# Will this change to a Trainium2 kernel pass its check?

The kernel runs 4 model parts in a row (deberta, vae, musicgen, opt350) on the 8 cores of one Trainium2 chip. It is written with Tile and Bass and kept as a source tree under src/, which a build step joins into one file. The check builds it, runs it in the instruction-level simulator with the race detector on, and compares the outputs with a reference. The source before the change passes.

## The change

~~~diff
--- a/src/common/arena.py
+++ b/src/common/arena.py
@@ -2,7 +2,7 @@
 from concourse import mybir
 import concourse.bass as bass
 from src.common.kit import F32, P
-LIMIT = 206 * 1024
+LIMIT = 207 * 1024
 ALIGN = 64
 @dataclass
 class Buf:
@@ -18,23 +18,29 @@
         for d in self.shape:
             n *= d
         return -(-n // ALIGN) * ALIGN
-def plan(bufs, stages):
-    at = {s: i for i, s in enumerate(stages)}
-    placed = []
-    for b in sorted(bufs, key=lambda b: (-b.bytes() * b.copies, at[b.first])):
+def _first_fit(bufs, at):
+    placed, offsets = [], {}
+    for b in bufs:
         lo, hi, need = at[b.first], at[b.last], b.bytes() * b.copies
         assert lo <= hi, b.name
-        busy = sorted((o.offset, o.offset + o.bytes() * o.copies) for o in placed if at[o.first] <= hi and at[o.last] >= lo)
+        busy = sorted((offsets[o.name], offsets[o.name] + o.bytes() * o.copies) for o in placed if at[o.first] <= hi and at[o.last] >= lo)
         off = 0
         for s, e in busy:
             if off + need <= s:
                 break
             off = max(off, e)
-        b.offset = off
+        offsets[b.name] = off
         placed.append(b)
-    top = max(b.offset + b.bytes() * b.copies for b in placed)
+    return max(offsets[b.name] + b.bytes() * b.copies for b in bufs), offsets
+def plan(bufs, stages):
+    at = {s: i for i, s in enumerate(stages)}
+    size, span = (lambda b: b.bytes() * b.copies), (lambda b: at[b.last] - at[b.first])
+    keys = [lambda b: (-size(b), at[b.first]), lambda b: (-span(b), -size(b)), lambda b: -size(b) * (1 + span(b)), lambda b: (at[b.first], -size(b))]
+    top, offsets = min((_first_fit(sorted(bufs, key=k), at) for k in keys), key=lambda r: r[0])
     assert top <= LIMIT, f"SBUF plan needs {top} bytes of {LIMIT}"
-    return {b.name: b for b in placed}
+    for b in bufs:
+        b.offset = offsets[b.name]
+    return {b.name: b for b in bufs}
 class Arena:
     def __init__(self, tc, sb_pool, ps_pool, table):
         self.tc, self.sb_pool, self.ps_pool, self.table = tc, sb_pool, ps_pool, table
--- a/src/common/exchange.py
+++ b/src/common/exchange.py
@@ -7,6 +7,13 @@
     _broadcast(kit, dst, src, repeat=pattern)
 def scatter(kit, dst, src, pattern):
     _broadcast(kit, dst, src, rearrange=pattern)
+def gather_each(kit, parts):
+    with kit.tc.collective(replica_groups=GROUP, shared_outs=[d for d, _, _ in parts], sems=len(parts)) as cc:
+        incs = [
+            cc.remote_dma_broadcast_einops(dst, src, remote_sem=sem, repeat=pattern) for sem, (dst, src, pattern) in zip(cc.sems, parts)
+        ]
+        for sem, inc, (dst, _, _) in zip(cc.sems, incs, parts):
+            cc.wait_inc(sem, inc, acquire=[dst])
 def _broadcast(kit, dst, src, **how):
     with kit.tc.collective(replica_groups=GROUP, shared_outs=[dst], sems=1) as cc:
         (sem,) = cc.sems
--- a/src/common/norms.py
+++ b/src/common/norms.py
@@ -1,23 +1,29 @@
-from src.common.kit import ACT, ALU, BF16, P
-def columns(kit, v, vb, mean, rstd, out, gain, bias, eps, bank):
+from src.common import order
+from src.common.kit import ACT, ALU, P
+def columns(kit, v, vb, sq, mean, rstd, out, gain, bias, eps, banks):
     nc = kit.nc
     _, tiles, cols = v.shape
     size = tiles * P
-    nc.vector.tensor_copy(vb, v)
-    ps = kit.bank(bank, [P, cols], name="ln")
+    ps = kit.bank(banks[0], [P, cols], name="ln")
     for k in range(tiles):
+        nc.scalar.copy(vb[:, k, :], v[:, k, :])
         nc.tensor.matmul(ps[:], kit.ones[:], vb[:, k, :], start=k == 0, stop=k == tiles - 1)
     nc.vector.tensor_scalar_mul(mean, ps[:], 1.0 / size)
-    nc.vector.tensor_sub(v, v, mean.unsqueeze(1).to_broadcast([P, tiles, cols]))
-    nc.scalar.activation(vb, v, ACT.Square)
-    ps = kit.bank(bank, [P, cols], name="ln")
+    ps = kit.bank(banks[1], [P, cols], name="ln")
     for k in range(tiles):
-        nc.tensor.matmul(ps[:], kit.ones[:], vb[:, k, :], start=k == 0, stop=k == tiles - 1)
-    nc.scalar.activation(rstd, ps[:], ACT.Ln, bias=kit.eps[:, eps : eps + 1], scale=1.0 / size)
-    nc.scalar.activation(rstd, rstd, ACT.Exp, scale=-0.5)
+        nc.vector.tensor_sub(v[:, k, :], v[:, k, :], mean)
+        nc.scalar.activation(sq[:, k, :], v[:, k, :], ACT.Square)
+        nc.tensor.matmul(ps[:], kit.ones[:], sq[:, k, :], start=k == 0, stop=k == tiles - 1)
+    ln_exp(kit, rstd, ps[:], 1.0 / size, eps)
     for k in range(tiles):
         nc.vector.scalar_tensor_tensor(v[:, k, :], v[:, k, :], gain(k), rstd, ALU.mult, ALU.mult)
         nc.scalar.add(out[:, k, :], v[:, k, :], bias(k))
+def ln_exp(kit, out, x, scale, eps):
+    a = kit.nc.scalar
+    load = a.preload_act_table_set("natural_log_exp_and_others")
+    ln = a.activation(out, x, ACT.Ln, bias=kit.eps[:, eps : eps + 1], scale=scale)
+    order.behind(kit, ln, load, "table")
+    a.activation(out, out, ACT.Exp, scale=-0.5)
 def rows(kit, x, out, st, eps, minus_half):
     nc = kit.nc
     width = x.shape[1]
--- a/src/common/stream.py
+++ b/src/common/stream.py
@@ -12,7 +12,7 @@
     return Load(buf, lambda ins: [((slice(0, 1), slice(None)), ins[name][:].rearrange("(a c) -> a c", a=1))])
 class Stream:
     def __init__(self, kit, loads):
-        self.kit, self.todo = kit, list(loads)
+        self.kit, self.todo, self.last = kit, list(loads), None
     def issue(self, upto, gate=None):
         kit = self.kit
         keys = [l.key for l in self.todo]
@@ -22,6 +22,7 @@
             for at, src in load.parts(kit.ins):
                 dma = kit.nc.sync.dma_start(out=t[at], in_=src)
                 order.after(kit, dma, gate, "stream gate")
-                gate = None
+                order.behind(kit, dma, self.last, "stream order")
+                gate, self.last = None, dma
         self.todo = self.todo[n:]
 
--- a/src/deberta/attention.py
+++ b/src/deberta/attention.py
@@ -52,6 +52,9 @@
                 out, kit.state["d_V"][:, b, 64 * h : 64 * h + 64], self.turned[u % 2][:, b, :], start=b == 0, stop=b == KB - 1
             )
         ev.mark("pv", last)
+    def keep_warm(self, n):
+        for _ in range(n):
+            self.kit.nc.tensor.matmul(self.score[0][:, 0:512], self.kit.ones[:], self.kit.filler[:], start=True, stop=True)
     def divide(self, u):
         v, ev, st, prob = self.kit.nc.vector, self.ev, self.st[u % 4], self.prob[u % 3]
         ev.wait(v, "exp", u + 1)
@@ -94,6 +97,8 @@
             for f, u in ((self.divide, k - 2), (self.move_scores, k), (self.move_low, k - 2)):
                 at(u) and f(u)
             at(k - 3) and ends(k - 3) and self.put(k - 3)
+            if k == N + 2:
+                self.keep_warm(26)
             for f, u in ((self.exp, k - 1), (self.move_high, k - 2)):
                 at(u) and f(u)
     def tiles(self):
@@ -106,7 +111,7 @@
         }
 def run(kit):
     kit.state["d_send"] = kit.sb("d_send")
-    kit.nc.gpsimd.memset(kit.state["d_send"][64:128, :, 1, :], 0.0)
+    kit.nc.vector.memset(kit.state["d_send"][64:128, :, 1, :], 0.0)
     p, done = Pipeline(kit), {}
     with kit.tc.tile_critical(name="d_attention", done=done):
         p.run()
--- a/src/deberta/ffn.py
+++ b/src/deberta/ffn.py
@@ -3,10 +3,10 @@
 from src.common.matmul import accumulate
 from src.deberta.config import COLS, EPS, FT, KT
 from src.deberta.plan import VECS
-def layer_norm(kit, v, out, gain, bias, bank):
-    scratch = [kit.sb(n) for n in ("d_vb", "d_mean", "d_rstd")]
+def layer_norm(kit, v, out, gain, bias, banks):
+    scratch = [kit.sb(n) for n in ("d_vb", "d_sq", "d_mean", "d_rstd")]
     norms.columns(
-        kit, v[:], *(s[:] for s in scratch), out[:], lambda k: VECS.column(kit, gain, k), lambda k: VECS.column(kit, bias, k), EPS, bank
+        kit, v[:], *(s[:] for s in scratch), out[:], lambda k: VECS.column(kit, gain, k), lambda k: VECS.column(kit, bias, k), EPS, banks
     )
 def project(kit):
     nc = kit.nc
@@ -19,7 +19,7 @@
         pairs += [(wo[0:64, g, 1, 128 * f : 128 * f + 128], rhs[0:64, g, 1]) for g in range(4)]
         last = accumulate(nc, ps[:], pairs)
         nc.vector.scalar_tensor_tensor(v[:, f, :], ps[:], VECS.column(kit, "o", f), xoT[:, f, :], ALU.add, ALU.add)
-    layer_norm(kit, v, x1, "g_a", "b_a", 4)
+    layer_norm(kit, v, x1, "g_a", "b_a", (4, 5))
     kit.state["d_x1"] = x1
     return last
 def run(kit):
@@ -41,6 +41,6 @@
     v, yT = kit.sb("d_v"), kit.sb("d_yT")
     for f in range(KT):
         nc.vector.scalar_tensor_tensor(v[:, f, :], acc[f // 3][:, f % 3, :], VECS.column(kit, "down", f), x1[:, f, :], ALU.add, ALU.add)
-    layer_norm(kit, v, yT, "g_m", "b_m", 6)
+    layer_norm(kit, v, yT, "g_m", "b_m", (6, 7))
     kit.state["d_yT"] = yT
 
--- a/src/deberta/output.py
+++ b/src/deberta/output.py
@@ -1,4 +1,4 @@
-from src.common import exchange
+from src.common import exchange, order
 from src.common.kit import BF16
 from src.deberta.config import KT
 def rows(kit):
@@ -10,7 +10,8 @@
         ps = kit.bank(6, [128, 3, 128], BF16, "yT")
         for j in range(3):
             for hf in range(2):
-                nc.tensor.transpose(ps[64 * hf : 64 * hf + 64, j, :], cols[:, 3 * half + j, hf, 0:64], kit.ident[:])
+                t = nc.tensor.transpose(ps[64 * hf : 64 * hf + 64, j, :], cols[:, 3 * half + j, hf, 0:64], kit.ident[:])
+                order.behind(kit, t, kit.marks["v_mix"], "output late")
         nc.scalar.copy(y[:, at], ps[:].rearrange("p a b -> p (a b)"))
         ps = kit.bank(7, [128, 2, 3, 128], BF16, "ysT")
         for j in range(3):
--- a/src/deberta/plan.py
+++ b/src/deberta/plan.py
@@ -33,11 +33,12 @@
         Buf("d_down", (FT, D), BF16, "d_load", "d_ffn"),
         Buf("d_v", (KT, COLS), F32, "d_mix", "d_out"),
         Buf("d_vb", (KT, COLS), BF16, "d_mix", "d_out"),
+        Buf("d_sq", (KT, COLS), BF16, "d_mix", "d_out"),
         Buf("d_mean", (COLS,), F32, "d_mix", "d_out"),
         Buf("d_rstd", (COLS,), F32, "d_mix", "d_out"),
         Buf("d_x1", (KT, COLS), BF16, "d_mix", "d_out"),
         Buf("d_hid", (FT, COLS), BF16, "d_ffn", "d_ffn"),
-        Buf("d_yT", (KT, COLS), BF16, "d_ffn", "v_out"),
+        Buf("d_yT", (KT, COLS), BF16, "d_ffn", "m_self"),
         Buf("d_yn", (D,), BF16, "v_c1", "end"),
         Buf("d_ys", (2, D), BF16, "v_c1", "end"),
         Buf("d_land", (8, D), BF16, "v_c1", "end"),
--- a/src/musicgen/attention.py
+++ b/src/musicgen/attention.py
@@ -83,12 +83,12 @@
     accumulate(kit.nc, ps[:], ((hT[:, k, :], st["m_wv"][:, k, :]) for k in range(KT)))
     kit.nc.scalar.copy(v[:], ps[:])
     mixes = attend(kit, 0, qT, kT, v, st["m_mask"][:])
+    x = project(kit, 0, mixes, st["m_wo"], x, True)
     between[0]()
-    x = project(kit, 0, mixes, st["m_wo"], x, True)
     hT = norm_T(kit, 1, x, 1024, "g_c", "b_c")
     qT = kit.sb("m_qT")
     heads(kit, st["m_wcq"], hT, 2, qT, 0.125)
     mixes = attend(kit, 1, qT, st["m_ckT"], st["m_cv"], None)
+    st["m_x"] = project(kit, 1, mixes, st["m_wco"], x, False)
     between[1]()
-    st["m_x"] = project(kit, 1, mixes, st["m_wco"], x, False)
 
--- a/src/musicgen/load.py
+++ b/src/musicgen/load.py
@@ -1,3 +1,4 @@
+from src.common import order
 from src.common.consts import diagonal
 from src.common.kit import ALU, BF16
 from src.common.matmul import accumulate
@@ -19,7 +20,8 @@
     nc, mem = kit.nc, kit.state["m_mem"]
     ps = kit.bank(6, [128, MT, 128], BF16, "memT")
     for k in range(MT):
-        nc.tensor.transpose(ps[:, k, :], mem[:, 128 * k : 128 * k + 128], kit.ident[:])
+        t = nc.tensor.transpose(ps[:, k, :], mem[:, 128 * k : 128 * k + 128], kit.ident[:])
+        order.behind(kit, t, kit.marks["v_mix"], "memory late")
     memT = kit.sb("m_memT")
     nc.vector.tensor_copy(memT[:], ps[:])
     ckT, cv = kit.sb("m_ckT"), kit.sb("m_cv")
--- a/src/opt350/attention.py
+++ b/src/opt350/attention.py
@@ -55,8 +55,8 @@
 def layer_norm(kit, i, v, out, gain, bias):
     scratch = kit.sb("o_ln", copy=i)
     norms.columns(
-        kit, v[:], kit.sb("o_vb", copy=i)[:], scratch[:, 0, :], scratch[:, 1, :], out[:],
-        lambda k: VECS.column(kit, gain, k), lambda k: VECS.column(kit, bias, k), EPS, 7,
+        kit, v[:], kit.sb("o_vb", copy=i)[:], kit.sb("o_sq", copy=i)[:], scratch[:, 0, :], scratch[:, 1, :], out[:],
+        lambda k: VECS.column(kit, gain, k), lambda k: VECS.column(kit, bias, k), EPS, (6, 7),
     )
 def run(kit):
     nc, st = kit.nc, kit.state
--- a/src/opt350/load.py
+++ b/src/opt350/load.py
@@ -1,3 +1,4 @@
+from src.common import order
 from src.common.consts import diagonal
 from src.common.kit import BF16
 from src.common.stream import Load, row, tiles
@@ -27,6 +28,7 @@
     for i in range(3):
         ps = kit.bank(6 + i % 2, [128, 8, 128], BF16, "kT")
         for j in range(8):
-            nc.tensor.transpose(ps[:, j, :], K[:, 8 * i + j, :], kit.ident[:])
+            t = nc.tensor.transpose(ps[:, j, :], K[:, 8 * i + j, :], kit.ident[:])
+            order.behind(kit, t, kit.marks["m_mix0"], "keys late")
         (nc.scalar.copy if i % 2 else nc.vector.tensor_copy)(KTt[:, 8 * i : 8 * i + 8, 0:128], ps[:])
 
--- a/src/opt350/plan.py
+++ b/src/opt350/plan.py
@@ -28,6 +28,7 @@
         Buf("o_mixes", (8, B), BF16, "o_attn", "o_attn"),
         Buf("o_v", cols, F32, "o_attn", "end", copies=2),
         Buf("o_vb", cols, BF16, "o_attn", "end", copies=2),
+        Buf("o_sq", cols, BF16, "o_attn", "end", copies=2),
         Buf("o_ln", (2, B), F32, "o_attn", "end", copies=2),
         Buf("o_x1", cols, BF16, "o_attn", "end"),
         Buf("o_hf", (FT, B), F32, "o_attn", "end"),
--- a/src/vae/attention.py
+++ b/src/vae/attention.py
@@ -17,21 +17,23 @@
     sq = kit.state["v_bias"][:, 1, :]
     nc.vector.tensor_scalar_mul(sq, VECS.span(kit, "b_q", KT), SCALE)
     spread = lambda v: v.unsqueeze(2).to_broadcast([128, KT, 128])
-    kv, qT = kit.sb("v_kv"), kit.sb("v_qT")
-    out = {}
-    for i, w in enumerate(("v_wk", "v_wq")):
-        ps = kit.bank(2 + i, [128, KT, 128], name="qk")
+    kT, v, qT = kit.sb("v_kv", copy=0), kit.sb("v_kv", copy=1), kit.sb("v_qT")
+    split = lambda t: t[:].rearrange("p (k c) -> p k c", k=KT)
+    def features(w, bank):
+        ps = kit.bank(bank, [128, KT, 128], name="qk")
         for f in range(KT):
             accumulate(nc, ps[:, f, :], ((kit.state[w][:, k, 128 * f : 128 * f + 128], h[:, k, :]) for k in range(KT)))
-        out[w] = ps
+        return ps
+    ps = features("v_wk", 2)
+    nc.vector.tensor_add(split(kT), ps[:], spread(VECS.span(kit, "b_k", KT)))
     ps = kit.bank(4, [128, C], name="v")
     accumulate(nc, ps[:], ((h[:, k, :], kit.state["v_wv"][:, k, :]) for k in range(KT)))
-    nc.vector.tensor_add(kv[:, 0, :].rearrange("p (k c) -> p k c", k=KT), out["v_wk"][:], spread(VECS.span(kit, "b_k", KT)))
-    nc.scalar.copy(kv[:, 1, :], ps[:])
-    kvs = kit.sb("v_kvs")
-    exchange.gather(kit, kvs[:], kv[:], "R p i c -> S p R i c")
-    nc.vector.scalar_tensor_tensor(qT[:], out["v_wq"][:], SCALE, spread(sq), ALU.mult, ALU.add)
-    kit.state.update(v_qT=qT, v_kvs=kvs)
+    nc.scalar.copy(v[:], ps[:])
+    ks, vs = kit.sb("v_kvs", copy=0), kit.sb("v_kvs", copy=1)
+    exchange.gather_each(kit, [(ks[:], kT[:], "R p c -> S p R c"), (vs[:], v[:], "R p c -> S p R c")])
+    ps = features("v_wq", 3)
+    nc.vector.scalar_tensor_tensor(qT[:], ps[:], SCALE, spread(sq), ALU.mult, ALU.add)
+    kit.state.update(v_qT=qT, v_ks=ks, v_vs=vs)
 def turn_x2(kit):
     nc, x2 = kit.nc, kit.state["v_x2"]
     ps = kit.bank(5, [128, C], F32, "x2n")
@@ -40,10 +42,10 @@
     x2n = kit.state["v_x2n"] = kit.sb("v_x2n")
     nc.scalar.copy(x2n[:], ps[:])
 def attend(kit):
-    nc, qT, kvs = kit.nc, kit.state["v_qT"], kit.state["v_kvs"]
+    nc, qT, ks, vs = kit.nc, kit.state["v_qT"], kit.state["v_ks"], kit.state["v_vs"]
     s = kit.bank(0, [128, POS], name="s")
     for r in (0, 4):
-        last = accumulate(nc, s[:, 128 * r : 128 * r + 512], ((qT[:, f, :], kvs[:, r : r + 4, 0, 128 * f : 128 * f + 128]) for f in range(KT)))
+        last = accumulate(nc, s[:, 128 * r : 128 * r + 512], ((qT[:, f, :], ks[:, r : r + 4, 128 * f : 128 * f + 128]) for f in range(KT)))
     kit.mark("v_kvs", last)
     prob, st = kit.sb("v_P"), kit.sb("v_st")
     softmax.rows(kit, s[:], prob[:], st, nc.vector)
@@ -55,7 +57,8 @@
     nc.scalar.copy(PT[:, 4:8, :], ps[:, 4:8, :])
     o = kit.bank(3, [128, KT, 128], name="mix")
     for f in range(KT):
-        accumulate(nc, o[:, f, :], ((kvs[:, r, 1, 128 * f : 128 * f + 128], PT[:, r, :]) for r in range(8)))
+        last = accumulate(nc, o[:, f, :], ((vs[:, r, 128 * f : 128 * f + 128], PT[:, r, :]) for r in range(8)))
+    kit.mark("v_mix", last)
     mixT = kit.sb("v_mixT")
     nc.vector.tensor_add(mixT[:], o[:], VECS.span(kit, "b_v", KT).unsqueeze(2).to_broadcast([128, KT, 128]))
     ps = kit.bank(4, [128, C], name="wo")
--- a/src/vae/plan.py
+++ b/src/vae/plan.py
@@ -29,8 +29,8 @@
         Buf("v_h", (KT, 128), BF16, "v_qkv", "v_qkv"),
         Buf("v_bias", (4, KT), F32, "v_c1", "v_qkv"),
         Buf("v_qT", (KT, 128), BF16, "v_qkv", "v_attn"),
-        Buf("v_kv", (2, C), BF16, "v_qkv", "v_attn"),
-        Buf("v_kvs", (8, 2, C), BF16, "v_qkv", "v_attn"),
+        Buf("v_kv", (C,), BF16, "v_qkv", "v_attn", copies=2),
+        Buf("v_kvs", (8, C), BF16, "v_qkv", "v_attn", copies=2),
         Buf("v_P", (POS,), BF16, "v_attn", "v_attn"),
         Buf("v_PT", (8, 128), BF16, "v_attn", "v_attn"),
         Buf("v_st", (4,), F32, "v_attn", "v_attn"),
~~~

## Review

The diff puts transposes behind kit.marks["v_mix"] and kit.marks["m_mix0"] and moves the end of d_yT from v_out to m_self. Where are marks set and read, and where do d_yT and the stage names appear in src/?

~~~text
$ grep -rnE 'marks|\.mark\(|d_yT|STAGES|stages|def (behind|after)|between' src
src/deberta/output.py:5:    nc, yT = kit.nc, kit.state["d_yT"]
src/deberta/plan.py:40:        Buf("d_yT", (KT, COLS), BF16, "d_ffn", "v_out"),
src/deberta/attention.py:36:        ev.mark("s", last)
src/deberta/attention.py:44:                ev.mark("t0" if b < SPLIT else "t1", last)
src/deberta/attention.py:54:        ev.mark("pv", last)
src/deberta/attention.py:58:        ev.mark("rc", v.reciprocal(st[:, 2:3], st[:, 1:2]))
src/deberta/attention.py:60:        ev.mark("nrm", v.tensor_scalar_mul(prob[:], prob[:], st[:, 2:3]))
src/deberta/attention.py:65:        ev.mark("cm", v.tensor_scalar(self.neg[u % 2][:], self.score[u % 2][:], -1.0, 3.0e38, ALU.mult, ALU.min, accum_out=low))
src/deberta/attention.py:69:        ev.mark("e0", v.tensor_copy(self.turned[u % 2][:, 0:SPLIT, :], self.t0))
src/deberta/attention.py:79:        ev.mark("oev", v.tensor_scalar_add(out, self.o[rows].rearrange("p (s c) -> p s c", c=n), bias[rows, :]))
src/deberta/attention.py:83:        ev.mark("exp", a.activation(self.prob[u % 3][:], self.neg[u % 2][:], ACT.Exp, bias=st[:, 0:1], scale=-1.0, accum_out=st[:, 1:2]))
src/deberta/attention.py:87:        ev.mark("e1", a.copy(self.turned[u % 2][:, SPLIT:, :], self.high[:]))
src/deberta/ffn.py:41:    v, yT = kit.sb("d_v"), kit.sb("d_yT")
src/deberta/ffn.py:45:    kit.state["d_yT"] = yT
src/musicgen/layer.py:6:def run(kit, between):
src/musicgen/layer.py:7:    attention.run(kit, between)
src/musicgen/attention.py:10:    kit.mark("m_in", nc.tensor.matmul(ps[:], kit.state["m_shift"][0:64, :], odd[0:64, 1, :], start=False, stop=True))
src/musicgen/attention.py:72:        kit.mark(f"m_mix{i}", accumulate(nc, ps[:], ((mixes[:, k, :], w[:, k, cols]) for k in range(KT))))
src/musicgen/attention.py:75:def run(kit, between):
src/musicgen/attention.py:86:    between[0]()
src/musicgen/attention.py:92:    between[1]()
src/vae/conv.py:13:    kit.mark(f"v_gn{i}", first)
src/vae/conv.py:42:    yT, xT = kit.state["d_yT"], kit.sb("v_xT")
src/vae/attention.py:47:    kit.mark("v_kvs", last)
src/schedule.py:6:STAGES = [
src/schedule.py:13:    bufs = consts.bufs(STAGES[0], STAGES[-1]) + d_plan.bufs() + v_plan.bufs() + m_plan.bufs() + o_plan.bufs()
src/schedule.py:14:    table = arena.plan(bufs, STAGES)
src/schedule.py:23:        kit.stream.issue("o_V", gate=kit.marks["v_kvs"])
src/schedule.py:27:        m_layer.run(kit, [lambda: between_self_and_cross(kit), lambda: v_layer.store(kit)])
src/schedule.py:36:def between_self_and_cross(kit):
src/schedule.py:38:    kit.stream.issue("o_down", gate=kit.marks["m_in"])
src/common/kit.py:18:        self._pid, self.marks = {}, {}
src/common/kit.py:24:        self.marks[name] = inst
src/common/arena.py:21:def plan(bufs, stages):
src/common/arena.py:22:    at = {s: i for i, s in enumerate(stages)}
src/common/order.py:5:def after(kit, later, earlier, why="hand order"):
src/common/order.py:8:def behind(kit, later, earlier, why="hand order"):
~~~

The grep showed marks set through kit.mark, d_yT read in src/deberta/output.py:5 and src/vae/conv.py:42, and stages listed in src/schedule.py:6. In which order do the functions emit, and at which stage do v_mix, m_mix0 and the d_yT reader fall?

~~~text
$ cat -n src/schedule.py | sed -n '1,60p'
1	from src.common import arena, consts, stream
2	from src.deberta import config as d_config, layer as d_layer, load as d_load, output as d_output, plan as d_plan
3	from src.musicgen import config as m_config, layer as m_layer, load as m_load, plan as m_plan
4	from src.opt350 import attention as o_attention, config as o_config, ffn as o_ffn, load as o_load, plan as o_plan
5	from src.vae import config as v_config, layer as v_layer, load as v_load, plan as v_plan
6	STAGES = [
7	    "d_load", "d_qkv", "d_attn", "d_mix", "d_ffn", "d_out", "v_c1", "v_c2", "v_qkv", "v_attn", "v_out",
8	    "m_self", "m_cross", "m_ffn", "o_qkv", "o_attn", "end",
9	]
10	def shard_spec():
11	    return {**d_config.SHARDS, **v_config.SHARDS, **m_config.SHARDS, **o_config.SHARDS}
12	def run(kit):
13	    bufs = consts.bufs(STAGES[0], STAGES[-1]) + d_plan.bufs() + v_plan.bufs() + m_plan.bufs() + o_plan.bufs()
14	    table = arena.plan(bufs, STAGES)
15	    sb_pool, ps_pool = arena.pools(kit.tc)
16	    with sb_pool as sb, ps_pool as ps:
17	        kit.arena = arena.Arena(kit.tc, sb, ps, table)
18	        consts.build(kit)
19	        loads = d_load.LOADS + v_load.LOADS + m_load.LOADS + o_load.LOADS
20	        kit.stream = stream.Stream(kit, loads)
21	        d_layer.run(kit, lambda: constants(kit))
22	        v_layer.run(kit)
23	        kit.stream.issue("o_V", gate=kit.marks["v_kvs"])
24	        m_layer.hand_over(kit)
25	        m_load.memory(kit)
26	        d_output.rows(kit)
27	        m_layer.run(kit, [lambda: between_self_and_cross(kit), lambda: v_layer.store(kit)])
28	        o_attention.run(kit)
29	        o_ffn.run(kit)
30	def constants(kit):
31	    for vecs in (v_plan.VECS, m_plan.VECS, o_plan.VECS):
32	        vecs.load(kit, kit.nc.gpsimd, 7)
33	    v_load.constants(kit)
34	    m_load.constants(kit)
35	    o_load.constants(kit)
36	def between_self_and_cross(kit):
37	    o_load.turn_keys(kit)
38	    kit.stream.issue("o_down", gate=kit.marks["m_in"])
39	    d_output.run(kit)
~~~

Schedule lines 22-39 show that d_output.rows follows v_layer.run and d_output.run sits in between_self_and_cross after turn_keys. Does src/deberta/output.py read d_yT only in rows, and which banks and engines does it use?

~~~text
$ cat -n src/deberta/output.py | sed -n '1,50p'
1	from src.common import exchange
2	from src.common.kit import BF16
3	from src.deberta.config import KT
4	def rows(kit):
5	    nc, yT = kit.nc, kit.state["d_yT"]
6	    cols = yT[:].rearrange("p k (hf c) -> p k hf c", hf=2)
7	    y, small = kit.sb("d_yn"), kit.sb("d_ys")
8	    for half in range(2):
9	        at = slice(384 * half, 384 * half + 384)
10	        ps = kit.bank(6, [128, 3, 128], BF16, "yT")
11	        for j in range(3):
12	            for hf in range(2):
13	                nc.tensor.transpose(ps[64 * hf : 64 * hf + 64, j, :], cols[:, 3 * half + j, hf, 0:64], kit.ident[:])
14	        nc.scalar.copy(y[:, at], ps[:].rearrange("p a b -> p (a b)"))
15	        ps = kit.bank(7, [128, 2, 3, 128], BF16, "ysT")
16	        for j in range(3):
17	            for hf in range(2):
18	                nc.tensor.transpose(ps[0:16, hf, j, :], cols[:, 3 * half + j, hf, 64:80], kit.ident[:])
19	        nc.scalar.copy(small[0:16, :, at], ps[0:16].rearrange("p h a b -> p h (a b)"))
20	    kit.state.update(d_yn=y, d_ys=small)
21	def run(kit):
22	    nc, y, small, out = kit.nc, kit.state["d_yn"], kit.state["d_ys"], kit.outs[0]
23	    land, tiny = kit.sb("d_land"), kit.sb("d_tiny")
24	    def sends(r):
25	        return [(land[:, r, :], y[:]), (tiny[16 * r : 16 * r + 16], small[0:16])]
26	    exchange.to_root(kit, [land[:], tiny[:]], sends, "y0")
27	    def store():
28	        nc.sync.dma_start(out=out[256:384, :], in_=y[:])
29	        nc.sync.dma_start(out=out[384:1280, :].rearrange("(r p) c -> p r c", p=128), in_=land[:, 1:8, :])
30	        lines = out[0:256, :].rearrange("(b hf q) c -> b q hf c", b=2, hf=2)
31	        nc.sync.dma_start(out=lines[0, 0:16], in_=small[0:16])
32	        nc.sync.dma_start(out=lines[0, 16:64], in_=tiny[16:64])
33	        nc.sync.dma_start(out=lines[1], in_=tiny[64:128])
34	    exchange.at_root(kit, store)
~~~

The same schedule lines leave open how a placed tile is bound to bytes. How do Arena and the pools in src/common/arena.py turn offsets, copies and banks into tiles?

~~~text
$ cat -n src/common/arena.py | sed -n '1,80p'
1	from dataclasses import dataclass
2	from concourse import mybir
3	import concourse.bass as bass
4	from src.common.kit import F32, P
5	LIMIT = 206 * 1024
6	ALIGN = 64
7	@dataclass
8	class Buf:
9	    name: str
10	    shape: tuple
11	    dtype: object
12	    first: str
13	    last: str
14	    copies: int = 1
15	    offset: int = -1
16	    def bytes(self):
17	        n = mybir.dt.size(self.dtype)
18	        for d in self.shape:
19	            n *= d
20	        return -(-n // ALIGN) * ALIGN
21	def plan(bufs, stages):
22	    at = {s: i for i, s in enumerate(stages)}
23	    placed = []
24	    for b in sorted(bufs, key=lambda b: (-b.bytes() * b.copies, at[b.first])):
25	        lo, hi, need = at[b.first], at[b.last], b.bytes() * b.copies
26	        assert lo <= hi, b.name
27	        busy = sorted((o.offset, o.offset + o.bytes() * o.copies) for o in placed if at[o.first] <= hi and at[o.last] >= lo)
28	        off = 0
29	        for s, e in busy:
30	            if off + need <= s:
31	                break
32	            off = max(off, e)
33	        b.offset = off
34	        placed.append(b)
35	    top = max(b.offset + b.bytes() * b.copies for b in placed)
36	    assert top <= LIMIT, f"SBUF plan needs {top} bytes of {LIMIT}"
37	    return {b.name: b for b in placed}
38	class Arena:
39	    def __init__(self, tc, sb_pool, ps_pool, table):
40	        self.tc, self.sb_pool, self.ps_pool, self.table = tc, sb_pool, ps_pool, table
41	        self.count = 0
42	    def sb(self, name, copy=0, shape=None, dtype=None):
43	        b = self.table[name]
44	        assert copy < b.copies
45	        self.count += 1
46	        return self.sb_pool.tile(
47	            [P, *(shape or b.shape)], dtype or b.dtype, name=f"{name}_{self.count}", offset=b.offset + copy * b.bytes()
48	        )
49	    def bank(self, first, shape, dtype=F32, name="ps"):
50	        self.count += 1
51	        return self.ps_pool.tile(list(shape), dtype, name=f"{name}_{self.count}", offset=first * 2048)
52	def pools(tc):
53	    return (
54	        tc.tile_pool(name="sb", bufs=1),
55	        tc.tile_pool(name="ps", bufs=1, space=bass.MemoryType.PSUM),
56	    )
~~~

Output.py lines 5-18 read d_yT in rows with banks 6 and 7; arena.py lines 42-51 place tiles at fixed offsets, and tracking is not shown there. What does the body of order.py say about behind?

~~~text
$ grep -rnE '.*' src/common/order.py
1:from concourse import mybir
2:def _dep(kit, later, earlier, kind, why):
3:    info = mybir.DependencyInfo(kind, mybir.DependencyReason.DATA)
4:    kit.tc.add_manual_dep(later.ins, earlier.ins.name, info, reason=why)
5:def after(kit, later, earlier, why="hand order"):
6:    if earlier is not None:
7:        _dep(kit, later, earlier, mybir.DependencyClass.Sync, why)
8:def behind(kit, later, earlier, why="hand order"):
9:    if earlier is not None:
10:        _dep(kit, later, earlier, mybir.DependencyClass.NoSync, why)
~~~

output.py calls exchange.to_root, and the diff replaces a call of exchange.gather with a new gather_each with one semaphore for each part. How do the existing collectives in src/common/exchange.py wait, and does gather_each differ from them?

~~~text
$ cat -n src/common/exchange.py | sed -n '1,60p'
1	from concourse import mybir
2	from concourse.replica_groups import get_cc_xor_peer_info
3	from src.common.kit import CORES
4	GROUP = [list(range(CORES))]
5	NODE = 128
6	def gather(kit, dst, src, pattern):
7	    _broadcast(kit, dst, src, repeat=pattern)
8	def scatter(kit, dst, src, pattern):
9	    _broadcast(kit, dst, src, rearrange=pattern)
10	def _broadcast(kit, dst, src, **how):
11	    with kit.tc.collective(replica_groups=GROUP, shared_outs=[dst], sems=1) as cc:
12	        (sem,) = cc.sems
13	        inc = cc.remote_dma_broadcast_einops(dst, src, remote_sem=sem, **how)
14	        cc.wait_inc(sem, inc, acquire=[dst])
15	def to_root(kit, land, sends, stream):
16	    with kit.tc.collective(replica_groups=GROUP, shared_outs=land, sems=1, stream=stream) as cc:
17	        (sem,) = cc.sems
18	        for arm in kit.tc.SwitchCoreId([mybir.EngineType.Pool], n=NODE):
19	            rank = arm.logical % CORES
20	            if rank:
21	                to = get_cc_xor_peer_info(arm.logical, rank)
22	                for dst, src in sends(rank):
23	                    cc.remote_dma(
24	                        dst, src, remote_sem=sem, pid=to.peer_pid, routing_id=to.peer_routing_id, dma_engine_mask=to.peer_dma_mask
25	                    )
26	            else:
27	                cc.wait_entry_barrier(synchronizes=[])
28	                peers = range(1, CORES)
29	                engines = [get_cc_xor_peer_info(arm.logical ^ r, r).peer_dma_mask.bit_count() for r in peers]
30	                cc.wait_inc(sem, sum(e * len(sends(r)) for e, r in zip(engines, peers)), acquire=land)
31	def at_root(kit, emit):
32	    for arm in kit.tc.SwitchCoreId([mybir.EngineType.SP], n=NODE):
33	        if arm.logical % CORES == 0:
34	            emit()
~~~

Arena.sb places copies at offset plus copy times bytes. Which MusicGen buffers and stages does src/musicgen/plan.py declare, and do those touched while d_yT or the memory transposes are pending start at m_self or before?

~~~text
$ cat -n src/musicgen/plan.py | sed -n '1,60p'
1	from src.common.arena import Buf
2	from src.common.kit import BF16, F32
3	from src.common.vectors import Pack, whole
4	from src.musicgen.config import D, FT, KT, MEM, MT
5	VECS = Pack("m_vecs", "d_load", "m_ffn", [whole(k, "musicgen_" + k, KT) for k in ("g_a", "b_a", "g_c", "b_c", "g_m", "b_m")])
6	def bufs():
7	    return VECS.bufs() + [
8	        *(Buf("m_w" + n, (KT, 128), BF16, "d_ffn", "m_self") for n in ("q", "k", "v")),
9	        Buf("m_wo", (KT, D), BF16, "d_ffn", "m_self"),
10	        Buf("m_wcq", (KT, 128), BF16, "d_ffn", "m_cross"),
11	        Buf("m_wck", (MT, 128), BF16, "d_ffn", "m_cross"),
12	        Buf("m_wcv", (MT, 128), BF16, "d_ffn", "m_cross"),
13	        Buf("m_wco", (KT, D), BF16, "d_ffn", "m_cross"),
14	        Buf("m_up", (KT, 512), BF16, "d_ffn", "m_ffn"),
15	        Buf("m_down", (FT, D), BF16, "d_ffn", "m_ffn"),
16	        Buf("m_mem", (MEM,), BF16, "d_ffn", "m_self"),
17	        Buf("m_memT", (MT, 128), BF16, "v_c1", "m_self"),
18	        Buf("m_shift", (128,), BF16, "d_load", "m_self"),
19	        Buf("m_mask", (128,), F32, "d_load", "m_self"),
20	        Buf("m_odd", (8, 512), BF16, "v_out", "m_self"),
21	        Buf("m_x", (D,), F32, "m_self", "m_ffn", copies=2),
22	        Buf("m_n", (D,), BF16, "m_self", "m_ffn"),
23	        Buf("m_hT", (KT, 128), BF16, "m_self", "m_ffn"),
24	        Buf("m_st", (32,), F32, "m_self", "m_ffn", copies=4),
25	        Buf("m_mhalf", (1,), F32, "d_load", "m_ffn"),
26	        Buf("m_qT", (128,), BF16, "m_self", "m_cross"),
27	        Buf("m_kT", (128,), BF16, "m_self", "m_cross"),
28	        Buf("m_v", (128,), BF16, "m_self", "m_cross"),
29	        Buf("m_ckT", (128,), BF16, "m_self", "m_cross"),
30	        Buf("m_cv", (128,), BF16, "m_self", "m_cross"),
31	        Buf("m_s", (2, 128), F32, "m_self", "m_cross"),
32	        Buf("m_P", (2, 128), BF16, "m_self", "m_cross"),
33	        Buf("m_PT", (2, 128), BF16, "m_self", "m_cross"),
34	        Buf("m_mixT", (128,), BF16, "m_self", "m_cross", copies=2),
35	        Buf("m_mixes", (8, 128), BF16, "m_self", "m_cross", copies=2),
36	        Buf("m_hid", (FT, 128), BF16, "m_ffn", "m_ffn"),
37	        Buf("m_part", (8, 128), F32, "m_ffn", "m_ffn"),
38	        Buf("m_parts", (8, 128), F32, "m_ffn", "m_ffn"),
39	        Buf("m_sum", (128,), BF16, "m_ffn", "m_ffn"),
40	        Buf("m_y2", (8, 128), BF16, "m_ffn", "o_qkv"),
41	    ]
~~~

Order.py shows behind adds a NoSync edge; MusicGen's plan shows stages to be weighed. Open hazards: keep_warm overwrites score[0], and changed placement exposes wrong lifetimes. In src/deberta/attention.py, do score, t0, high and o share banks, and who still reads them at k == N + 2?

~~~text
$ cat -n src/deberta/attention.py | sed -n '8,87p'
8	N = len(UNITS)
9	SPLIT = 3
10	KINDS = ("s", "cm", "exp", "rc", "nrm", "t0", "t1", "e0", "e1", "pv", "oev")
11	def ends(u):
12	    return UNITS[u][0] > 0
13	class Pipeline:
14	    def __init__(self, kit):
15	        self.kit, self.ev = kit, Events(kit, "da", KINDS)
16	        self.score = [kit.bank(3 * i, [128, S], name="s") for i in range(2)]
17	        self.low = kit.bank(6, [128, 512], F32, "low")
18	        self.high = kit.bank(7, [128, KB - SPLIT, 128], BF16, "high")
19	        self.neg = [kit.sb("d_neg", copy=i) for i in range(2)]
20	        self.prob = [kit.sb("d_P", copy=i) for i in range(3)]
21	        self.turned = [kit.sb("d_PT", copy=i) for i in range(2)]
22	        self.st = [kit.sb("d_st", copy=i) for i in range(4)]
23	        self.send = kit.state["d_send"]
24	        self.t0 = self.low[:].bitcast(BF16)[:, 0 : 128 * SPLIT].rearrange("p (b c) -> p b c", c=128)
25	        self.o = self.low[:, 256:384]
26	    def scores(self, u):
27	        kit, ev, (h, m) = self.kit, self.ev, UNITS[u]
28	        QT, KTt, T = (kit.state[n] for n in ("d_QT", "d_KT", "d_T"))
29	        t, rows, ps = h // 2, slice(64 * (h % 2), 64 * (h % 2) + 64), self.score[u % 2]
30	        ev.wait(kit.nc.tensor, "cm", u - 1)
31	        q, j = QT[rows, t, 128 * m : 128 * m + 128], 1024 - 256 * m
32	        for c0, n in CHUNKS:
33	            kit.nc.tensor.matmul(ps[:, c0 : c0 + n], q, KTt[rows, t, c0 : c0 + n], start=True, stop=False)
34	        for c0, n in CHUNKS:
35	            last = kit.nc.tensor.matmul(ps[:, c0 : c0 + n], kit.anti[:], T[:, h, j + c0 : j + c0 + n], start=False, stop=True)
36	        ev.mark("s", last)
37	    def turn(self, u):
38	        kit, ev = self.kit, self.ev
39	        ev.wait(kit.nc.tensor, "nrm", u + 1)
40	        for b in range(KB):
41	            out = self.t0[:, b] if b < SPLIT else self.high[:, b - SPLIT]
42	            last = kit.nc.tensor.transpose(out, self.prob[u % 3][:, 128 * b : 128 * b + 128], kit.ident[:])
43	            if b in (SPLIT - 1, KB - 1):
44	                ev.mark("t0" if b < SPLIT else "t1", last)
45	    def mix(self, u):
46	        kit, ev, h = self.kit, self.ev, UNITS[u][0]
47	        for kind, n in (("e0", u + 1), ("e1", u + 1), ("oev", sum(ends(i) for i in range(u)))):
48	            ev.wait(kit.nc.tensor, kind, n)
49	        out = self.o[64 * (h % 2) : 64 * (h % 2) + 64]
50	        for b in range(KB):
51	            last = kit.nc.tensor.matmul(
52	                out, kit.state["d_V"][:, b, 64 * h : 64 * h + 64], self.turned[u % 2][:, b, :], start=b == 0, stop=b == KB - 1
53	            )
54	        ev.mark("pv", last)
55	    def divide(self, u):
56	        v, ev, st, prob = self.kit.nc.vector, self.ev, self.st[u % 4], self.prob[u % 3]
57	        ev.wait(v, "exp", u + 1)
58	        ev.mark("rc", v.reciprocal(st[:, 2:3], st[:, 1:2]))
59	        ev.wait(v, "rc", u + 1)
60	        ev.mark("nrm", v.tensor_scalar_mul(prob[:], prob[:], st[:, 2:3]))
61	    def move_scores(self, u):
62	        v, ev = self.kit.nc.vector, self.ev
63	        ev.wait(v, "s", u + 1)
64	        low = self.st[u % 4][:, 0:1]
65	        ev.mark("cm", v.tensor_scalar(self.neg[u % 2][:], self.score[u % 2][:], -1.0, 3.0e38, ALU.mult, ALU.min, accum_out=low))
66	    def move_low(self, u):
67	        v, ev = self.kit.nc.vector, self.ev
68	        ev.wait(v, "t0", u + 1)
69	        ev.mark("e0", v.tensor_copy(self.turned[u % 2][:, 0:SPLIT, :], self.t0))
70	    def put(self, u):
71	        v, ev, (h, m) = self.kit.nc.vector, self.ev, UNITS[u]
72	        ev.wait(v, "pv", u + 1)
73	        t, rows = h // 2, slice(0, 128 if h < 2 else 64)
74	        bias = VECS.column(self.kit, "v01" if h < 2 else "v2")
75	        if m == 0:
76	            out, n = self.send[rows, :, t, 64:80], 16
77	        else:
78	            out, n = self.send[rows, 2 * m - 2 : 2 * m, t, 0:64], 64
79	        ev.mark("oev", v.tensor_scalar_add(out, self.o[rows].rearrange("p (s c) -> p s c", c=n), bias[rows, :]))
80	    def exp(self, u):
81	        a, ev, st = self.kit.nc.scalar, self.ev, self.st[u % 4]
82	        ev.wait(a, "cm", u + 1)
83	        ev.mark("exp", a.activation(self.prob[u % 3][:], self.neg[u % 2][:], ACT.Exp, bias=st[:, 0:1], scale=-1.0, accum_out=st[:, 1:2]))
84	    def move_high(self, u):
85	        a, ev = self.kit.nc.scalar, self.ev
86	        ev.wait(a, "t1", u + 1)
87	        ev.mark("e1", a.copy(self.turned[u % 2][:, SPLIT:, :], self.high[:]))
~~~

The waits at lines 82, 57, 59 and 39 put the reads of both score tiles before the PE turn that precedes k == N + 2, so keep_warm overwrites nothing unread. The placement hazard remains open. Which OPT buffers have which stages?

~~~text
$ grep -rnE '\.issue\(|Buf\("(o|c|k|i)|"o_|filler|Load\(' src
src/opt350/plan.py:5:VECS = Pack("o_vecs", "d_load", "end", [whole(k, "opt350_b_" + k, 1) for k in ("q", "k")] + [whole("b_up", "opt350_b_up", FT)] + [
src/opt350/plan.py:10:        *(Buf("o_w" + n, (KT, 128), BF16, "v_attn", "o_qkv") for n in ("q", "k", "v")),
src/opt350/plan.py:11:        Buf("o_wo", (KT, D), BF16, "v_attn", "o_attn"),
src/opt350/plan.py:12:        Buf("o_up", (KT, FF), BF16, "v_attn", "end"),
src/opt350/plan.py:13:        Buf("o_down", (FT, D), BF16, "v_attn", "end"),
src/opt350/plan.py:14:        Buf("o_bv", (128,), BF16, "v_attn", "o_qkv"),
src/opt350/plan.py:15:        Buf("o_K", (B, 128), BF16, "v_attn", "m_cross"),
src/opt350/plan.py:16:        Buf("o_V", (B, 128), BF16, "v_attn", "o_attn"),
src/opt350/plan.py:17:        Buf("o_KT", (B, 129), BF16, "m_self", "o_attn"),
src/opt350/plan.py:18:        Buf("o_Q", (B, 64), BF16, "d_load", "o_attn"),
src/opt350/plan.py:19:        Buf("o_vs", (128,), BF16, "d_load", "o_attn"),
src/opt350/plan.py:20:        Buf("o_diag", (B, 2), BF16, "d_load", "o_attn"),
src/opt350/plan.py:21:        Buf("o_new", (B, 2), BF16, "o_attn", "o_attn"),
src/opt350/plan.py:22:        Buf("o_xT", cols, BF16, "o_qkv", "end"),
src/opt350/plan.py:23:        Buf("o_P", (129,), BF16, "o_attn", "o_attn"),
src/opt350/plan.py:24:        Buf("o_PT", (64,), BF16, "o_attn", "o_attn"),
src/opt350/plan.py:25:        Buf("o_st", (4,), F32, "o_attn", "o_attn"),
src/opt350/plan.py:26:        Buf("o_pn", (1,), F32, "o_attn", "o_attn"),
src/opt350/plan.py:27:        Buf("o_mixT", (B,), BF16, "o_attn", "o_attn"),
src/opt350/plan.py:28:        Buf("o_mixes", (8, B), BF16, "o_attn", "o_attn"),
src/opt350/plan.py:29:        Buf("o_v", cols, F32, "o_attn", "end", copies=2),
src/opt350/plan.py:30:        Buf("o_vb", cols, BF16, "o_attn", "end", copies=2),
src/opt350/plan.py:31:        Buf("o_ln", (2, B), F32, "o_attn", "end", copies=2),
src/opt350/plan.py:32:        Buf("o_x1", cols, BF16, "o_attn", "end"),
src/opt350/plan.py:33:        Buf("o_hf", (FT, B), F32, "o_attn", "end"),
src/opt350/plan.py:34:        Buf("o_hid", (FT, B), BF16, "o_attn", "end"),
src/opt350/plan.py:35:        Buf("o_part", cols, F32, "o_attn", "end"),
src/opt350/plan.py:36:        Buf("o_parts", (8, *cols), F32, "o_attn", "end"),
src/opt350/plan.py:37:        Buf("o_y3T", cols, BF16, "end", "end"),
src/opt350/plan.py:38:        Buf("o_y3", (D,), BF16, "end", "end"),
src/opt350/attention.py:11:    xT = kit.state["o_xT"] = kit.sb("o_xT")
src/opt350/attention.py:15:    xT, Q, KTt, vs = (st[n] for n in ("o_xT", "o_Q", "o_KT", "o_vs"))
src/opt350/attention.py:19:        accumulate(nc, ps[n][:], ((st["o_w" + n][:, k, :], xT[:, k, :]) for k in range(KT)))
src/opt350/attention.py:27:    pairs = [(xT[:, k, :], st["o_wv"][:, k, :]) for k in range(KT)]
src/opt350/attention.py:28:    accumulate(nc, ps[:], [(kit.ones[0:1, 0:B], st["o_bv"][0:1, :])] + pairs)
src/opt350/attention.py:34:    accumulate(nc, s[:], ((st["o_Q"][:, b, :], st["o_KT"][:, b, :]) for b in range(B)))
src/opt350/attention.py:35:    prob, sm = kit.sb("o_P"), kit.sb("o_st")
src/opt350/attention.py:39:    pn, new = kit.sb("o_pn"), kit.sb("o_new")
src/opt350/attention.py:41:    nc.vector.tensor_scalar_mul(new[0:64], st["o_diag"][0:64], pn[0:64, :])
src/opt350/attention.py:42:    PT = kit.sb("o_PT")
(85 lines in all)
~~~

The list gave OPT stages, with stream-loaded o tiles from v_attn; it was cut before the issue lines. v_layer.store now follows the second MusicGen projection. Which VAE buffers does src/vae/plan.py declare to v_out or later, and does any lifetime end before its last user?

~~~text
$ cat -n src/vae/plan.py | sed -n '8,60p'
8	    sq = (KT, C)
9	    return VECS.bufs() + [
10	        Buf("v_c1", (3, *sq), BF16, "d_attn", "v_c1"),
11	        Buf("v_c2", (3, *sq), BF16, "d_attn", "v_c2"),
12	        Buf("v_wq", sq, BF16, "d_attn", "v_qkv"),
13	        Buf("v_wk", sq, BF16, "d_attn", "v_qkv"),
14	        Buf("v_wv", sq, BF16, "d_attn", "v_qkv"),
15	        Buf("v_wo", sq, BF16, "d_attn", "v_out"),
16	        Buf("v_bo", (C,), BF16, "d_attn", "v_out"),
17	        Buf("v_mask", (18,), F32, "d_load", "v_c2"),
18	        Buf("v_group", (128,), F32, "d_load", "v_qkv"),
19	        Buf("v_mhalf", (KT,), F32, "d_load", "v_qkv"),
20	        Buf("v_xT", (KT, 128), BF16, "d_ffn", "v_qkv"),
21	        Buf("v_ex", (KT, 4), F32, "v_c1", "v_qkv", copies=3),
22	        Buf("v_all", (8, KT, 4), F32, "v_c1", "v_qkv", copies=3),
23	        Buf("v_gn", (136,), F32, "v_c1", "v_qkv", copies=3),
24	        Buf("v_stat", (KT, 6), F32, "v_c1", "v_qkv", copies=3),
25	        Buf("v_ends", (2, KT), F32, "v_c1", "v_c2"),
26	        Buf("v_wide", (KT, 130), BF16, "v_c1", "v_c2", copies=2),
27	        Buf("v_x2", (KT, 128), F32, "v_c2", "v_out"),
28	        Buf("v_x2n", (C,), F32, "v_c2", "v_out"),
29	        Buf("v_h", (KT, 128), BF16, "v_qkv", "v_qkv"),
30	        Buf("v_bias", (4, KT), F32, "v_c1", "v_qkv"),
31	        Buf("v_qT", (KT, 128), BF16, "v_qkv", "v_attn"),
32	        Buf("v_kv", (2, C), BF16, "v_qkv", "v_attn"),
33	        Buf("v_kvs", (8, 2, C), BF16, "v_qkv", "v_attn"),
34	        Buf("v_P", (POS,), BF16, "v_attn", "v_attn"),
35	        Buf("v_PT", (8, 128), BF16, "v_attn", "v_attn"),
36	        Buf("v_st", (4,), F32, "v_attn", "v_attn"),
37	        Buf("v_mixT", (KT, 128), BF16, "v_attn", "v_out"),
38	        Buf("v_y1", (C,), BF16, "v_out", "end"),
39	        Buf("v_land", (8, C), BF16, "v_out", "end"),
40	    ]
~~~

VAE lifetimes at lines 10-39 give v_y1 and v_land to end, so the later store at src/schedule.py:27 cannot outlive them. Still open: gather_each's two increments, two shared outputs and the table preload. Where does lib define collective, wait_inc and preload_act_table_set?

~~~text
$ grep -rnE 'def (collective|wait_inc|remote_dma_broadcast_einops|preload_act_table_set|wait_entry_barrier)|shared_outs|natural_log_exp_and_others' lib/concourse
(library or docs, not printed)
~~~

The grep pointed to the collective wrapper in lib/concourse/tile.py, with wait_inc at 727, and an example with two semaphores at 671. Do the documented protocol and wait_inc from line 666 allow two sends under two semaphores with a separate acquire of each output?

~~~text
$ cat -n lib/concourse/tile.py | sed -n '666,745p'
(library or docs, not printed)
~~~

Lines 669-681 and 727-743 of lib/concourse/tile.py showed several semaphore slots in one collective and a wait tied to one slot that acquires its own buffer; the internals of barrier release and the preload method were not shown. Does the changed kernel pass with these leftovers open?

## Verdict

1. The change picks the best of four placements, adds square buffers, splits the key/value exchange, reorders MusicGen projections, and adds NoSync edges and warm-up matmuls.
2. Placement: src/schedule.py:24-27 allocates MusicGen tiles in memory() before rows() reads d_yT (src/deberta/output.py:5). m_ckT and m_cv start at m_self (src/musicgen/plan.py:29-30), so the old end v_out allowed overlap; the new end m_self separates them. VAE tiles stored late live to end (src/vae/plan.py:38-39). o_K lives to m_cross, o_KT to o_attn.
3. Warm-up: the waits at src/deberta/attention.py:82, 57, 59 and 39 chain score reads (cm) to exp, rc, nrm and the PE turn; the last turn stands before the writes to score[0], so no unread score is lost.
4. Exchange: in gather_each each part has its own semaphore, and its wait_inc names that semaphore and lists that part's output in acquire=, so neither wait can be met by the other part's increments. Source release was not read; open, likely safe.
5. Order edges: v_mix is marked in v_layer.run before src/schedule.py:25-26. m_mix0 (src/musicgen/attention.py:72) is now marked before between[0] reaches turn_keys. Both point backwards in program order, so likely no cycle. The stream chain also points backwards.
6. Open: the placement's top against 207 KiB, the filler tile and the table preload. The weightiest risk is placement exposing a short lifetime; the d_yT extension closes the one found.

Forecast: passes.

## The check

~~~text
tile_stack_deberta_vae_musicgen_opt350.py: 40 modules, 1432 lines
Relative error of output 0 in the simulator: 3.257e-03
Relative error of output 1 in the simulator: 3.986e-03
Relative error of output 2 in the simulator: 4.686e-03
Relative error of output 3 in the simulator: 1.006e-02
1 passed
~~~

## What the pass rests on

The kernel passed with all four outputs close to the reference, and that alone does not show which guard mattered. The late read of d_yT in src/deberta/output.py rows, after m_load.memory allocates m_self tiles, was the weightiest risk. Does the passing kernel fail once the end stage of d_yT returns to v_out?

The end stage m_self of d_yT in src/deberta/plan.py keeps its bytes apart from tiles that begin at m_self, such as m_ckT and m_cv, which m_load.memory allocates before d_output.rows reads d_yT. With v_out the planner may give those bytes to such a tile. Tile then has to release d_yT to open the newcomer while the transposes of rows still want it, and likely finds a wait that cannot be met at the build.

~~~diff
--- a/src/deberta/plan.py
+++ b/src/deberta/plan.py
@@ -38,7 +38,7 @@
         Buf("d_rstd", (COLS,), F32, "d_mix", "d_out"),
         Buf("d_x1", (KT, COLS), BF16, "d_mix", "d_out"),
         Buf("d_hid", (FT, COLS), BF16, "d_ffn", "d_ffn"),
-        Buf("d_yT", (KT, COLS), BF16, "d_ffn", "m_self"),
+        Buf("d_yT", (KT, COLS), BF16, "d_ffn", "v_out"),
         Buf("d_yn", (D,), BF16, "v_c1", "end"),
         Buf("d_ys", (2, D), BF16, "v_c1", "end"),
         Buf("d_land", (8, D), BF16, "v_c1", "end"),
~~~

If the bytes meet m_ckT and m_cv, the build should end in a deadlock over tile slots, with no core run.

~~~text
tile_stack_deberta_vae_musicgen_opt350.py: 40 modules, 1432 lines
E   concourse.bass_interp.DeadlockException: Deadlock detected!
E   Tile yT_229_2250 (needed by I-2251, InstMatmult from src/deberta/output.py:13) is waiting for a slot of tag 'offset=12288 bytes=2048 bufs=1 align_bytes=32' of pool 'ps' (bufs=1); all of that tag's slots are held by ck_225_2232.
E   Tile ysT_230_2258 (needed by I-2259, InstMatmult from src/deberta/output.py:19) is waiting for a slot of tag 'offset=14336 bytes=2048 bufs=1 align_bytes=32' of pool 'ps' (bufs=1); all of that tag's slots are held by cv_226_2240.
E   Tile m_ckT_223_2230 (needed by I-2239, InstTensorCopy from src/musicgen/load.py:30) is waiting for a slot of tag 'offset=179968 bytes=256 bufs=1 align_bytes=32' of pool 'sb' (bufs=1); live tiles on the bytes of that tag's free slots: d_yT_160_1768.
E   Tile m_cv_224_2231 (needed by I-2247, InstTensorCopy from src/musicgen/load.py:33) is waiting for a slot of tag 'offset=180224 bytes=256 bufs=1 align_bytes=32' of pool 'sb' (bufs=1); live tiles on the bytes of that tag's free slots: d_yT_160_1768.
E   If the tiles on a line above must be live at the same time, raise bufs= for their tag or give some of them another tag.
E   If tiles on the same bytes must be live at the same time, give one of them other bytes, for example with offset= or a larger ring window.
Core 0 deadlocked waiting for tile slot yT_229_2250 (space=PSUM, bytes=262144, tag=Some("offset=12288 bytes=2048 bufs=1 align_bytes=32_ps_98")) in I-2251
Core 0 deadlocked waiting for tile slot ysT_230_2258 (space=PSUM, bytes=262144, tag=Some("offset=14336 bytes=2048 bufs=1 align_bytes=32_ps_98")) in I-2259
Core 0 deadlocked waiting for tile slot m_ckT_223_2230 (space=SB, bytes=32768, tag=Some("offset=179968 bytes=256 bufs=1 align_bytes=32_sb_95")) in I-2239
Core 0 deadlocked waiting for tile slot m_cv_224_2231 (space=SB, bytes=32768, tag=Some("offset=180224 bytes=256 bufs=1 align_bytes=32_sb_95")) in I-2247
(cores stuck: [0]; every core's waits and its program are in check.log)
1 failed
~~~

## Why

In src/deberta/plan.py the change ends d_yT at m_self, the stage where m_ckT and m_cv begin, so the planner keeps their bytes apart. m_load.memory comes before d_output.rows, which still reads d_yT. With the end put back to v_out, the build deadlocked on tile slots: m_ckT and m_cv waited for bytes of the live d_yT, so the copies into them could not start, ck and cv held banks 6 and 7, and yT and ysT, written by the transposes that read d_yT, waited for those banks. The runs do not isolate the split exchange, the warm-up matmuls or the NoSync edges.

The source before the change passed with v_out under its single placement order; under the changed planner v_out failed, when m_ckT and m_cv got bytes of d_yT, and m_self held.

Read before the verdict: src/schedule.py:1-60, src/deberta/output.py:1-50, src/common/arena.py:1-80, src/common/exchange.py:1-60, src/musicgen/plan.py:1-60, src/deberta/attention.py:8-87, src/vae/plan.py:8-60, lib/concourse/tile.py:666-745.
